# Will this change to a Trainium2 kernel pass its check?

The kernel runs 3 model parts in a row (qformer, siglip, santa) on the 8 cores of one Trainium2 chip. It is written with Tile and Bass and kept as a source tree under src/, which a build step joins into one file. The check builds it, runs it in the instruction-level simulator with the race detector on, and compares the outputs with a reference. The source before the change passes.

## The change

~~~diff
--- a/src/common/exchange.py
+++ b/src/common/exchange.py
@@ -23,9 +23,19 @@
                 self.cc.remote_dma(dst, src, remote_sem=self.slots[name], **route)
             total = len(sends) * bin(route["dma_engine_mask"]).count("1")
         self.cc.wait_inc(self.slots[name], total, acquire=list(self.posts[name]))
+    def to_half(self, name, sends):
+        slot = self.slots[name]
+        for arm in self.kit.tc.SwitchCoreId([mybir.EngineType.Pool], n=NODE):
+            rank = arm.logical % CORES
+            for other in range(rank % 2, CORES, 2):
+                for dst, src in sends(rank // 2):
+                    self.cc.remote_dma(dst, src, remote_sem=slot, **self.route(arm.logical, arm.logical - rank + other))
+            arrivals = [(len(sends(o // 2)), self.route(o, rank)["dma_engine_mask"]) for o in range(rank % 2, CORES, 2)]
+            total = sum(n * bin(mask).count("1") for n, mask in arrivals)
+            self.cc.wait_inc(slot, total, acquire=list(self.posts[name]))
     def to_first(self, name, sends):
         slot = self.slots[name]
-        masks = {rank: self.route(8 * 0 + rank, 0)["dma_engine_mask"] for rank in range(CORES)}
+        masks = {rank: self.route(rank, 0)["dma_engine_mask"] for rank in range(CORES)}
         for arm in self.kit.tc.SwitchCoreId([mybir.EngineType.Pool], n=NODE):
             rank = arm.logical % CORES
             for dst, src in sends(rank):
--- a/src/common/stream.py
+++ b/src/common/stream.py
@@ -21,6 +21,9 @@
                         s.wait("sp", (line, s.count[line]))
                     marks.append(s.mark(line, kit.sp.dma_start(dst, src), 16))
                 s.keep(marks, tensor)
+    def pause(self, gate):
+        with section(self.kit, "pause"):
+            self.kit.sp.wait_ge(self.kit.lines.gate, gate)
 def small(s, line, queue, loads):
     for _, dst, src in loads:
         mark = s.mark(line, s.engines[queue].dma_start(dst, src), 16)
--- a/src/qformer/close.py
+++ b/src/qformer/close.py
@@ -27,13 +27,13 @@
     for h in range(2):
         marks.append(copy(s, "dve", plan.mixT[h * 64 : (h + 1) * 64, 4:6, :], thirds[:, here, h, :, :].squeeze(1)))
     return marks
-def project(s, plan, banks, w, picked):
+def project(s, plan, banks, mix, w, picked=None):
     marks = []
     for i, at in enumerate(CHUNKS):
         out = s.kit.f32(banks[i])[:, : c.CHUNK]
-        pairs = [(plan.mixT[:, t, :], w[:, t, at]) for t in range(K)]
-        chain(s, out, pairs[:4], [picked[0]], start=False, stop=False)
-        marks.append(chain(s, out, pairs[4:], picked[1:], start=False))
+        pairs = [(mix[:, t, :], w[:, t, at]) for t in range(K)]
+        chain(s, out, pairs[:4], picked[:1] if picked else (), start=False, stop=False)
+        marks.append(chain(s, out, pairs[4:], picked[1:] if picked else (), start=False))
     return marks
 def norm(s, plan, banks, turn_banks, projected, out, columns, fill=None):
     kit, stats = s.kit, plan.stats.view(2, 128)
--- a/src/qformer/fold.py
+++ b/src/qformer/fold.py
@@ -1,4 +1,3 @@
-from src.common.matmul import copy, flips
 from src.common.norm import normalize, statistics
 from src.qformer import config as c
 from src.qformer.close import CHUNKS
@@ -16,13 +15,9 @@
     for i, at in enumerate(CHUNKS):
         done.append(s.op("dve", [centred[i], root], call, plan.y0[:, at], plan.rows[:, at], stats.rs, plan.b_m[:, at], alu.mult, alu.add))
     return marks[0], done
-def hand_over(s, plan, bank, eps, rows):
+def hand_over(s, plan, eps, rows):
     first, second = plan.y0[:, CHUNKS[0]], plan.y0[:, CHUNKS[1]]
     stats = plan.stats.view(3, 32)
     root, _ = statistics(s, stats, [first, second, first], eps, [[rows[0]], [rows[1]], []])
-    ready = normalize(s, "dve", stats, plan.xn0[:, :], plan.y0[:, :], [root])
-    out = s.kit.bf16(bank)[:, : c.TILES * 32]
-    moves = [(out[:, t * 32 : (t + 1) * 32], plan.xn0[:, t * 128 : (t + 1) * 128]) for t in range(c.TILES)]
-    flipped = flips(s, moves, [ready])
-    return copy(s, "dve", plan.xn0T[:, :], out, [flipped])
+    return normalize(s, "dve", stats, plan.xn0[:, :], plan.y0[:, :], [root])
 
--- a/src/qformer/layer.py
+++ b/src/qformer/layer.py
@@ -47,12 +47,18 @@
         s.rest(plan.memT, plan.w_ck, plan.b_ck, plan.norm_a, plan.norm_a16)
     wires.swap("keys", source.key_swap(plan))
 def first_close(kit, plan, wires, stream):
-    with section(kit, "first_close") as s:
-        rows = (0, 1)
-        close.residual(s, plan, rows, plan.b_o, rows=plan.x)
+    rows = (0, 1)
+    with section(kit, "first_pick") as s:
+        done = close.residual(s, plan, rows, plan.b_o, rows=plan.x)
         picked = close.pick(s, plan, plan.all1_a, plan.all1_b)
         gate = s.gate(picked[0])
-        projected = close.project(s, plan, rows, plan.w_o, picked)
+        s.keep([done], plan.x, plan.b_o)
+        s.banks([done], *rows)
+        s.keep(picked, plan.mixT)
+        s.rest(plan.all1_a, plan.all1_b, kit.consts.eye, kit.consts.ones)
+    stream.batch("w_v of siglip", gate)
+    with section(kit, "first_close") as s:
+        projected = close.project(s, plan, rows, plan.mixT, plan.w_o)
         evacs = []
         def fill():
             evacs.extend(source.values(s, plan, m, bank, engine) for m, bank, engine in ((0, 4, "act"), (2, 5, "dve")))
@@ -65,10 +71,12 @@
         s.banks([normed[2]], 6)
         s.banks([normed[5]], 3)
         s.banks([normed[2], normed[5]], 0, 1)
-        s.rest(plan.x, plan.all1_a, plan.all1_b, plan.mixT, plan.xn, plan.w_o, plan.w_cv, plan.memT, plan.b_o)
-        s.rest(plan.norm_a, *plan.stats.tensors, *kit.consts.close)
-    stream.batch("w_v of siglip", gate)
+        s.rest(plan.mixT, plan.xn, plan.w_o, plan.w_cv, plan.memT)
+        s.rest(plan.norm_a, *plan.stats.tensors, kit.consts.eye, kit.consts.power)
     wires.swap("values", source.value_swap(plan))
+def to_half(plan):
+    third = lambda g: slice(g % 2 * 64, g % 2 * 64 + 64)
+    return lambda g: [(plan.mixT2[:, g, :], plan.mix2_a[:, :]), (plan.mixT2[third(g), 4 + g // 2, :], plan.mix2_b[:, :])]
 def cross_attention(kit, plan, wires):
     with section(kit, "cross_attention") as s:
         s.op("pool", (), kit.pool.tensor_copy, plan.norm_c[:, :, :], plan.norm_c16[:, :, :])
@@ -96,7 +104,7 @@
         s.banks([turned[2]], 4)
         s.rest(plan.x1T, plan.w_cq, plan.cq_a, plan.cq_b, plan.ck_a, plan.ck_b, plan.cv, plan.cp, plan.cpT)
         s.rest(plan.b_cq, plan.b_cv, plan.norm_c, plan.norm_c16, *plan.soft.tensors, kit.consts.eye, kit.consts.zeros, kit.consts.spill)
-    wires.post("mix2", [gather(plan.all2_a[:, :, :], plan.mix2_a[:, :], ROWS), gather(plan.all2_b[:, :, :], plan.mix2_b[:, :], ROWS)])
+    wires.to_half("mix2", to_half(plan))
 def feed_forward(kit, plan, wires, stream, pack):
     consts = kit.consts
     with section(kit, "feed_forward") as s:
@@ -106,9 +114,8 @@
         sums, banks = (4, 7), (5, 6, 0, 1, 2, 3)
         mlp.start(s, plan, sums)
         warm(s, 12, 3)
-        picked = close.pick(s, plan, plan.all2_a, plan.all2_b)
-        gate = s.gate(picked[0])
-        projected = close.project(s, plan, rows, plan.w_co, picked)
+        projected = close.project(s, plan, rows, plan.mixT2, plan.w_co)
+        gate = s.gate(projected[0])
         normed = close.norm(s, plan, rows, (2, 3), projected, plan.x2T, plan.norm_c, lambda: warm(s, 14, 5))
         hid = [mlp.up(s, plan, pack, 0, banks[0], normed), mlp.up(s, plan, pack, 1, banks[1])]
         mlp.residual(s, plan, sums)
@@ -123,7 +130,7 @@
         s.banks([out[0]], 4)
         s.banks([out[1]], 7)
         s.banks([hid[5]], 5, 6, 0, 1, 3)
-        s.rest(plan.x1T, plan.x2T, plan.all2_a, plan.all2_b, plan.mixT, plan.xn, plan.w_co, plan.w_up, plan.w_down, plan.hid)
+        s.rest(plan.x1T, plan.x2T, plan.mixT2, plan.xn, plan.w_co, plan.w_up, plan.w_down, plan.hid)
         s.rest(plan.b_co, plan.b_down, pack.cols, plan.norm_c, *plan.stats.tensors, *consts.close, *consts.quarter)
         s.rest(consts.zeros, consts.spill)
         s.banks([hid[5]], 2)
@@ -135,15 +142,16 @@
         warm(s, 10, 0)
         summed, rows = fold.rows(s, plan, (5, 6))
         gate = s.gate(summed)
-        warm(s, 16, 1)
-        done = fold.hand_over(s, plan, 0, after.EPS, rows)
+        warm(s, 20, 1)
+        done = fold.hand_over(s, plan, after.EPS, rows)
         s.keep(rows, plan.y0)
-        s.keep([done], plan.xn0T)
+        s.keep([done], plan.xn0)
         s.banks([done], 0, 1, 5, 6)
-        s.rest(plan.parts, plan.rows, plan.y0, plan.xn0, plan.g_m, plan.b_m, *plan.stats.tensors[:4])
-        s.rest(consts.fold, consts.eye, consts.power, consts.zeros)
+        s.rest(plan.parts, plan.rows, plan.y0, plan.g_m, plan.b_m, *plan.stats.tensors[:4])
+        s.rest(consts.fold, consts.power, consts.zeros)
     stream.batch("w_down b of siglip", gate)
-    wires.post("xn0", [gather(plan.all_xn0T[:, :, :], plan.xn0T[:, :], ROWS)])
+    wires.post("xn0", [gather(plan.all_xn0[:, :, :], plan.xn0[:, :], "R (t r) n -> S (R r) t n", t=2)])
+def rows_out(kit, plan, wires):
     wires.post("y0", [gather(plan.all_y0[:, :, :], plan.y0[:, :], "R (t r) n -> S (R r) t n", t=2)])
 def output(kit, plan):
     rows = kit.outs[0][:, :].rearrange("(t p) n -> p t n", t=2)
--- a/src/qformer/plan.py
+++ b/src/qformer/plan.py
@@ -56,7 +56,7 @@
                 "cq_b": bf(64, c.HALF),
             },
         ).values()
-        self.rows, self.xn0 = lay("act", {"rows0": ([32, c.DIM], F32), "xn0": bf(32, c.DIM)}, at=12288).values()
+        (self.rows,) = lay("act", {"rows0": ([32, c.DIM], F32)}, at=12288).values()
         self.wire(kit)
         self.vectors(kit)
     def wire(self, kit):
@@ -70,12 +70,11 @@
                 "all1_b": bf(64, 8, c.HALF),
                 "mix2_a": bf(128, c.HALF),
                 "mix2_b": bf(64, c.HALF),
-                "all2_a": bf(128, 8, c.HALF),
-                "all2_b": bf(64, 8, c.HALF),
+                "mixT2": bf(128, c.TILES, c.HALF),
                 "part": bf(128, c.DIM),
                 "parts": bf(128, c.DIM),
-                "xn0T": bf(128, c.TILES * 32),
-                "all_xn0T": bf(128, 8, c.TILES * 32),
+                "xn0": bf(32, c.DIM),
+                "all_xn0": bf(128, 2, c.DIM),
                 "y0": bf(32, c.DIM),
                 "all_y0": bf(128, 2, c.DIM),
             },
@@ -87,10 +86,9 @@
             "keys": [self.ck_a[:, 1, :], self.ck_b[:, 1, :]],
             "values": [self.cv[:, 4:8, :]],
             "mix1": [self.all1_a[:, :, :], self.all1_b[:, :, :]],
-            "mix2": [self.all2_a[:, :, :], self.all2_b[:, :, :]],
+            "mix2": [self.mixT2[:, :, :]],
             "parts": [self.parts[:, :]],
-            "xn0": [self.all_xn0T[:, :, :]],
-            "y0": [self.all_y0[:, :, :]],
+            "xn0": [self.all_xn0[:, :, :]],
         }
     def vectors(self, kit):
         row = lambda n: ([1, n], BF16)
--- a/src/santa/attention.py
+++ b/src/santa/attention.py
@@ -15,17 +15,20 @@
         marks.append(copy(s, engine, plan.kT[:, 3 * n : 3 * n + 3, : c.PAST], bank, [done]))
     return marks
 def spread(s, plan):
-    kit = s.kit
-    arrived = plan.q_in[:, :, :].rearrange("p R (h m i) -> p i m R h", h=2, i=2)
+    kit, thin = s.kit, c.THIN
+    part = lambda at: plan.received[:, :, c.COLS + at : c.COLS + at + thin]
+    row = copy(s, "act", plan.k_row[:, :].rearrange("p (R n) -> p R n", R=8), part(0))
+    values = part(thin).unsqueeze(1).to_broadcast([c.BLOCK, c.BLOCK, 8, thin])
+    v_out = copy(s, "pool", plan.v[NEW, :, 2, :].rearrange("p b (R n) -> p b R n", R=8), values)
+    heads = kit.bf16(3)[:, : c.HEADS * c.BLOCK]
+    cuts = [(heads[:, g * c.BLOCK : (g + 1) * c.BLOCK], plan.received[:, g // 2, g % 2 * 128 : g % 2 * 128 + 128]) for g in range(16)]
+    flipped = flips(s, cuts)
+    turned = kit.bf16(4)[:, : c.BLOCK]
+    key = flips(s, [(turned, plan.k_row[:, :])], [row])
+    by_pair = heads.rearrange("p (g m i) -> p i m g", g=c.HEADS, i=2)
     for i in range(2):
-        out = plan.q[:, i::2, 16 * i : 16 * i + 16].rearrange("p m (R h) -> p m R h", h=2)
-        q_out = copy(s, "dve", out, arrived[:, i, :, :, :])
-    row = copy(s, "dve", plan.k_row[:, :].rearrange("p (R n) -> p R n", R=8), plan.kv_in[:, :, : c.THIN])
-    turned = kit.bf16(4)[:, : c.BLOCK]
-    flipped = flips(s, [(turned, plan.k_row[:, :])], [row])
-    k_out = copy(s, "dve", plan.kT[:, :, c.PAST :], turned.unsqueeze(1).to_broadcast([128, c.BLOCK, c.BLOCK]), [flipped])
-    values = plan.kv_in[:, :, c.THIN :].unsqueeze(1).to_broadcast([c.BLOCK, c.BLOCK, 8, c.THIN])
-    v_out = copy(s, "pool", plan.v[NEW, :, 2, :].rearrange("p b (R n) -> p b R n", R=8), values)
+        q_out = copy(s, "dve", plan.q[:, i::2, 16 * i : 16 * i + 16], by_pair[:, i, :, :], [flipped], scale=c.SCALE)
+    k_out = copy(s, "dve", plan.kT[:, :, c.PAST :], turned.unsqueeze(1).to_broadcast([128, c.BLOCK, c.BLOCK]), [key])
     return q_out, k_out, v_out
 def scores(s, plan, spread_marks):
     kit, marks = s.kit, []
--- a/src/santa/layer.py
+++ b/src/santa/layer.py
@@ -10,31 +10,30 @@
         warm(s, 6, 4)
         project.start(s, plan)
         arrived = project.arrive(s, plan, received)
-        q_out, kv_out = project.project(s, plan, arrived)
-        s.keep([q_out], plan.q_out)
-        s.keep([kv_out], plan.kv_out)
+        sent = project.project(s, plan, arrived)
+        s.keep([sent], plan.sent)
         s.keep([blank], plan.q)
         s.banks(keys, 0, 1)
-        s.banks([q_out], 2, 4)
-        s.banks([kv_out], 3)
-        s.rest(received, plan.hT, plan.w_q, plan.w_kv, plan.b_kv, plan.k, plan.kT, plan.pack.cols)
+        s.banks([sent], 2, 4, 5, 6)
+        s.rest(received, plan.hT, plan.w, plan.b, plan.k, plan.kT, plan.pack.cols)
         s.rest(kit.consts.eye, kit.consts.ones, kit.consts.zeros)
-    wires.post("q", [scatter(plan.q_in[:, :, :], plan.q_out[:, :, :], "R p S n -> S p R n")])
-    wires.post("kv", [scatter(plan.kv_in[:, :, :], plan.kv_out[:, :], "R (S b) n -> S b R n")])
+    wires.post("qkv", [scatter(plan.received[:, :, :], plan.sent[:, :], "R (S b) n -> S b R n")])
 def attend(kit, plan, wires):
     with section(kit, "santa_attention") as s:
         warm(s, 10, 7)
         *ready, values = attention.spread(s, plan)
+        gate = s.gate(values)
         scored = attention.scores(s, plan, ready)
         warm(s, 8, 0)
         exps, last, mixed = attention.attend(s, plan, scored, values)
         s.keep([mixed], plan.mix)
-        s.banks([mixed], 0, 4)
+        s.banks([mixed], 0, 3, 4)
         s.banks([exps[1]], 5, 6)
         s.banks([last], 7)
-        s.rest(plan.q_in, plan.kv_in, plan.q, plan.k_row, plan.kT, plan.v, plan.p, plan.pT, plan.own, plan.far)
+        s.rest(plan.received, plan.q, plan.k_row, plan.kT, plan.v, plan.p, plan.pT, plan.own, plan.far)
         s.rest(*plan.soft.tensors, kit.consts.eye, kit.consts.zeros)
     wires.post("mix", [gather(plan.all_mix[:, :, :], plan.mix[:, :], ROWS)])
+    return gate
 def finish(kit, plan, wires, x):
     with section(kit, "santa_close") as s:
         close.residual(s, plan, x)
--- a/src/santa/loads.py
+++ b/src/santa/loads.py
@@ -7,16 +7,18 @@
         tile = lambda j, n: past[:, 0, j * 128 : j * 128 + n, :].rearrange("b s e -> s b e")
         parts = [(dst[:, :, j, :], tile(j, 128)) for j in range(2)]
         yield f"{name} of santa", dst, [*parts, (dst[0:64, :, 2, :], tile(2, 64))]
-    yield by_rows("w_q of santa", plan.w_q, ins["santa_w_q"])
-    rows = lambda name: ins["santa_" + name].rearrange("(k p) n -> p k n", p=128)
-    parts = [(plan.w_kv[:, :, i * c.THIN : (i + 1) * c.THIN], rows(name)) for i, name in enumerate(("w_k", "w_v"))]
-    yield "w_kv of santa", plan.w_kv, parts
+    parts, at = [], 0
+    for name in ("w_q", "w_k", "w_v"):
+        src = ins["santa_" + name].rearrange("(k p) n -> p k n", p=128)
+        parts.append((plan.w[:, :, at : at + src.shape[2]], src))
+        at += src.shape[2]
+    yield "w_qkv of santa", plan.w, parts
     yield by_rows("w_o of santa", plan.w_o, ins["santa_w_o"])
 def late_vectors(kit, plan):
     ins, pack = kit.ins, plan.pack
-    for name in ("g_a", "b_a", "b_q"):
+    for name in ("g_a", "b_a"):
         yield from pack.load_flat(name + " of santa", ins["santa_" + name])
     yield row(plan.b_o, ins["santa_b_o"])
-    for i, name in enumerate(("b_k", "b_v")):
-        yield row(plan.b_kv, ins["santa_" + name], at=i * c.THIN)
+    for name, at in (("b_q", 0), ("b_k", c.COLS), ("b_v", c.COLS + c.THIN)):
+        yield row(plan.b, ins["santa_" + name], at=at)
 
--- a/src/santa/plan.py
+++ b/src/santa/plan.py
@@ -6,7 +6,7 @@
         bf = lambda *shape: (list(shape), BF16)
         lay = kit.line_up
         for name, tensor in {
-            **lay("a4", {"t_w_q": bf(128, c.TILES, c.COLS), "t_w_kv": bf(128, c.TILES, 2 * c.THIN)}),
+            **lay("a4", {"t_w": bf(128, c.TILES, c.COLS + 2 * c.THIN)}),
             **lay("a3", {"t_k": bf(128, c.BLOCK, 3, 128), "t_v": bf(128, c.BLOCK, 3, 128)}),
             **lay("act", {"t_kT": bf(128, c.BLOCK, c.KEYS), "t_w_o": bf(128, c.TILES, c.COLS)}),
             **lay("kv", {"t_hT": bf(128, c.TILES, c.ROWS), "t_q": bf(128, c.BLOCK, 32), "k_row": bf(c.BLOCK, 128)}),
@@ -14,10 +14,8 @@
             **lay(
                 "wire",
                 {
-                    "t_q_out": bf(128, 8, 24),
-                    "t_q_in": bf(128, 8, 24),
-                    "t_kv_out": bf(c.ROWS, 2 * c.THIN),
-                    "t_kv_in": bf(c.BLOCK, 8, 2 * c.THIN),
+                    "t_sent": bf(c.ROWS, c.COLS + 2 * c.THIN),
+                    "received": bf(c.BLOCK, 8, c.COLS + 2 * c.THIN),
                     "t_mix": bf(128, c.HEADS * c.BLOCK),
                     "t_all_mix": bf(128, 8, c.HEADS * c.BLOCK),
                     "t_y2": bf(c.ROWS, c.COLS),
@@ -28,14 +26,14 @@
         }.items():
             setattr(self, name.removeprefix("t_"), tensor)
         self.pack = pack
-        rows = {"b_kv": bf(1, 2 * c.THIN), "t_b_o": bf(1, c.COLS)}
+        rows = {"t_b": bf(1, c.COLS + 2 * c.THIN), "t_b_o": bf(1, c.COLS)}
         rows |= {"own": bf(2, 32), "far": bf(2, 6, c.BLOCK), "own32": ([2, 32], F32), "far32": ([2, 6, c.BLOCK], F32)}
-        self.b_kv, self.b_o, self.own, self.far, self.own32, self.far32 = lay("vec", rows, vec_at).values()
-        self.soft = Soft(kit, "sa", "vec", vec_at + 1344, 128, 2)
-    def posts(self):
+        self.b, self.b_o, self.own, self.far, self.own32, self.far32 = lay("vec", rows, vec_at).values()
+        self.soft = Soft(kit, "sa", "vec", vec_at + 1856, 128, 2)
+    def posts(self, before):
         return {
-            "q": [self.q_in[:, :, :]],
-            "kv": [self.kv_in[:, :, :]],
+            "y1": [before.all_y1[:, :, :, :]],
+            "qkv": [self.received[:, :, :]],
             "mix": [self.all_mix[:, :, :]],
             "y2": [self.all_y2[:, :, :]],
         }
--- a/src/santa/project.py
+++ b/src/santa/project.py
@@ -1,27 +1,25 @@
-from src.common.matmul import add_col, affine_col, chain, copy
+from src.common.matmul import affine_col, chain, copy, flips
 from src.santa import config as c
+BANKS = (4, 5, 6)
+ORDER = (0, 3, 1, 2, 4, 9, 10, 5, 11, 6, 12, 7, 8, 13, 15, 14)
+def start(s, plan):
+    out, n = s.kit.f32(2)[: c.ROWS, : c.COLS + 2 * c.THIN], c.ROWS
+    s.op("pe", (), s.kit.pe.matmul, out, s.kit.consts.ones[:, :n], plan.b[:, :], start=True, stop=False)
 def arrive(s, plan, received):
-    grouped = received[:, 0:6, :].rearrange("p R (k r) -> p k R r", k=c.ONCE_TILES)
-    marks = []
-    for t in range(c.TILES):
-        engine = ("dve", "act", "dve", "pool")[t % 4]
-        out = plan.hT[:, t, :].rearrange("p (R r) -> p R r", r=16)
+    kit, marks = s.kit, {}
+    spot = lambda t: kit.bf16(BANKS[t // 3])[:, t % 3 * 128 : t % 3 * 128 + c.ROWS]
+    rows = slice(0, c.ROWS)
+    flipped = [
+        flips(s, [(spot(t), received[rows, t * 128 : (t + 1) * 128]) for t in range(3 * n, 3 * n + 3)]) for n in range(3)
+    ]
+    for t in ORDER:
+        once = t % c.ONCE_TILES
         cols = plan.pack.col("g_a of santa", t), plan.pack.col("b_a of santa", t)
-        marks.append(affine_col(s, engine, out, grouped[:, t % c.ONCE_TILES, :, :], *cols))
+        engine = ("dve", "act", "dve")[once // 3]
+        marks[t] = affine_col(s, engine, plan.hT[:, t, :], spot(once), *cols, [flipped[once // 3]])
     return marks
-def start(s, plan):
-    out = s.kit.f32(3)[: c.ROWS, : 2 * c.THIN]
-    s.op("pe", (), s.kit.pe.matmul, out, s.kit.consts.ones[:, : c.ROWS], plan.b_kv[:, :], start=True, stop=False)
 def project(s, plan, arrived):
-    kit = s.kit
-    q, kv = kit.f32(2), kit.f32(3)[: c.ROWS, : 2 * c.THIN]
-    for h in range(c.OWN):
-        cols, at = slice(h * c.HEAD, (h + 1) * c.HEAD), slice(h * c.ROWS, (h + 1) * c.ROWS)
-        q_done = chain(s, q[:, at], [(plan.w_q[:, t, cols], plan.hT[:, t, :]) for t in range(c.TILES)], each=arrived)
-    kv_done = chain(s, kv, [(plan.hT[:, t, :], plan.w_kv[:, t, :]) for t in range(c.TILES)], start=False)
-    for h in range(c.OWN):
-        at = q[:, h * c.ROWS : (h + 1) * c.ROWS].rearrange("p (s b) -> p s b", b=c.BLOCK)
-        out = plan.q_out[:, :, h * c.BLOCK : (h + 1) * c.BLOCK]
-        q_out = add_col(s, "dve", out, at, plan.pack.col("b_q of santa", h), [q_done], scale=c.SCALE)
-    return q_out, copy(s, "act", plan.kv_out[:, :], kv, [kv_done])
+    out = s.kit.f32(2)[: c.ROWS, : c.COLS + 2 * c.THIN]
+    done = chain(s, out, [(plan.hT[:, t, :], plan.w[:, t, :]) for t in ORDER], start=False, each=[arrived[t] for t in ORDER])
+    return copy(s, "dve", plan.sent[:, :], out, [done])
 
--- a/src/schedule.py
+++ b/src/schedule.py
@@ -32,7 +32,7 @@
         stream = Stream(kit, loads)
         wires = Exchange(kit, one.posts())
         start(kit, one, two, three)
-        stream.batch("w_cq")
+        stream.batch("w_o")
         qformer.self_attention(kit, one, wires)
         qformer.source_keys(kit, one, wires)
         qformer.first_close(kit, one, wires, stream)
@@ -40,16 +40,19 @@
         qformer.feed_forward(kit, one, wires, stream, two.pack)
         qformer.hand_over(kit, one, wires, stream)
         wires.close()
+        wires = Exchange(kit, two.posts(one))
+        qformer.rows_out(kit, one, wires)
+        siglip.attend(kit, two, wires, stream, one.all_xn0)
         qformer.output(kit, one)
-        wires = Exchange(kit, two.posts())
-        siglip.attend(kit, two, wires, stream, one.all_xn0T)
         siglip.feed_forward(kit, two, wires, stream, one.all_y0)
         siglip.hand_over(kit, two, wires, three)
         wires.close()
+        wires = Exchange(kit, three.posts(two))
+        siglip.rows_out(kit, two, wires)
+        santa.columns(kit, three, wires, two.all_xn3)
+        gate = santa.attend(kit, three, wires)
+        stream.pause(gate)
         siglip.output(kit, two)
-        wires = Exchange(kit, three.posts())
-        santa.columns(kit, three, wires, two.all_xn3T)
-        santa.attend(kit, three, wires)
         santa.finish(kit, three, wires, two.x2_cols)
         wires.close()
         santa.output(kit, three)
--- a/src/siglip/attention.py
+++ b/src/siglip/attention.py
@@ -4,13 +4,16 @@
 DIMS = slice(0, c.HEAD)
 UNITS = [(h, i) for h in range(c.HEADS) for i in range(2)]
 def arrive(s, plan, received):
-    grouped = received[:, :, :].rearrange("p R (k t r) -> p k t R r", k=c.ONCE_TILES, t=2)
-    marks = []
+    kit, flipped, marks = s.kit, [], []
+    banks = (0, 5, 6, 7, 3, 4)
+    for t, bank in enumerate(banks):
+        spots = kit.bf16(bank)[:, 0:256]
+        cut = slice(t * 128, (t + 1) * 128)
+        flipped.append(flips(s, [(spots[:, i * 128 : (i + 1) * 128], received[:, i, cut]) for i in range(2)]))
     for t in range(c.TILES):
-        engine = ("dve", "act")[t % 2]
-        out = plan.hT[:, t, :].rearrange("p (t R r) -> p t R r", t=2, r=16)
+        once, engine = t % c.ONCE_TILES, ("dve", "act")[t % 2]
         cols = plan.pack.col("g_a", t), plan.pack.col("b_a", t)
-        marks.append(affine_col(s, engine, out, grouped[:, t % c.ONCE_TILES, :, :, :], *cols))
+        marks.append(affine_col(s, engine, plan.hT[:, t, :], kit.bf16(banks[once])[:, 0:256], *cols, [flipped[once]]))
     return marks
 def project(s, plan, arrived):
     kit, pack = s.kit, plan.pack
@@ -22,7 +25,7 @@
     q_out = [add_col(s, "dve", plan.q[:, h, :], q[:, h * 256 : (h + 1) * 256], pack.col("b_q", h, DIMS), [q_done], c.SCALE) for h in range(2)]
     k_out = []
     for h, engine in enumerate(("act", "dve")):
-        done = chain(s, k[h], pairs(plan.w_k, h))
+        done = chain(s, k[h], pairs(plan.w_k, h), arrived[-2:])
         k_out.append(add_col(s, engine, plan.k[:, h, :], k[h], pack.col("b_k", h, DIMS), [done]))
     rows = lambda i: [(plan.hT[:, t, i * 128 : (i + 1) * 128], plan.w_v[:, t, :]) for t in range(c.TILES)]
     chain(s, v[:, 0 : c.COLS], rows(0))
--- a/src/siglip/config.py
+++ b/src/siglip/config.py
@@ -21,7 +21,6 @@
     "b_v thin": 1,
     "b_up": 6,
     **dict.fromkeys(("g_a of santa", "b_a of santa"), 16),
-    "b_q of santa": 2,
 }
 def hidden(m):
     return min(128, HIDDEN - m * 128)
--- a/src/siglip/fold.py
+++ b/src/siglip/fold.py
@@ -1,4 +1,4 @@
-from src.common.matmul import copy, flips
+from src.common.matmul import copy
 from src.common.norm import finish_statistics, normalize
 from src.siglip import config as c
 from src.siglip.close import CHUNKS
@@ -13,7 +13,7 @@
 def widen(s, plan, rows):
     copy(s, "pool", plan.y1_wide[:, : c.DIM], plan.y1[0:16, :], rows)
     return copy(s, "pool", plan.y1_wide[:, c.DIM :], plan.y1[0:16, :TWICE])
-def hand_over(s, plan, bank, eps, rows):
+def hand_over(s, plan, eps, rows):
     kit, stats = s.kit, plan.stats.view(5, 16)
     st, cuts = stats.st, (0, 448, TWICE, c.DIM)
     for i in range(3):
@@ -21,9 +21,5 @@
         seen = s.op("dve", rows, kit.dve.bn_stats, entry, chunk)
     again = s.op("dve", [seen], kit.dve.tensor_copy, st[:, 0:12], st[:, 12:24])
     root = finish_statistics(s, stats, eps, again)
-    ready = normalize(s, "dve", stats, plan.xnt[:, :], plan.y1[0:16, :], [root])
-    out = kit.bf16(bank)[:, : c.TILES * 16]
-    moves = [(out[:, t * 16 : (t + 1) * 16], plan.xnt[:, t * 128 : (t + 1) * 128]) for t in range(c.TILES)]
-    flipped = flips(s, moves, [ready])
-    return copy(s, "dve", plan.xn3T[:, :], out, [flipped])
+    return normalize(s, "dve", stats, plan.xn3[:, :], plan.y1[0:16, :], [root])
 
--- a/src/siglip/layer.py
+++ b/src/siglip/layer.py
@@ -59,18 +59,19 @@
         keys = keys_ahead.past_keys(s, next_plan, (0, 1), (6, 7), "act")
         rows = fold.rows(s, plan, (3, 4, 2))
         warm(s, 16, 0)
-        done = fold.hand_over(s, plan, 5, after.EPS, rows)
+        done = fold.hand_over(s, plan, after.EPS, rows)
         wide = fold.widen(s, plan, rows)
-        s.keep([done], plan.xn3T)
+        s.keep([done], plan.xn3)
         s.keep(rows, plan.y1)
         s.keep([wide], plan.y1_wide)
         s.banks(rows, 3, 4, 2)
-        s.banks([done], 5, 0)
+        s.banks([done], 0)
         s.banks(keys, 6, 7)
-        s.rest(plan.parts, plan.y1, plan.xnt, next_plan.k, next_plan.kT, *plan.stats.tensors[:4])
+        s.rest(plan.parts, plan.y1, next_plan.k, next_plan.kT, *plan.stats.tensors[:4])
         s.rest(kit.consts.fold, kit.consts.eye, kit.consts.power, kit.consts.zeros)
-    wires.post("xn3", [gather(plan.all_xn3T[:, :, :], plan.xn3T[:, :], "R p n -> S p R n")])
+    wires.post("xn3", [gather(plan.all_xn3[:, :], plan.xn3[:, :], "R r n -> S (R r) n")])
     wires.post("cols3", [scatter(plan.x2_cols[:, :], plan.y1_wide[:, :], "R r (S n) -> S (R r) n")])
+def rows_out(kit, plan, wires):
     wires.post("y1", [gather(plan.all_y1[:, :, :, :], plan.y1[:, :], "R (t r) n -> S t R r n", t=2)])
 def output(kit, plan):
     kit.sp.dma_start(kit.outs[1][:, :], plan.all_y1[:, :, :, :].rearrange("t R r n -> (t R r) n"))
--- a/src/siglip/plan.py
+++ b/src/siglip/plan.py
@@ -24,10 +24,10 @@
                 },
             ),
             **lay("kv", {"s_xn": bf(128, c.DIM), "hmT": bf(128, c.TILES, c.HALF), "s_hid": bf(128, c.HIDDEN_TILES, c.HALF)}),
-            **lay("row", {"x": bf(128, c.ONCE), "x1": bf(128, c.DIM), "s_xnt": bf(16, c.DIM)}),
+            **lay("row", {"x": bf(128, c.ONCE), "x1": bf(128, c.DIM)}),
             **lay("wire", {"s_mix_a": bf(128, 8, c.HALF), "s_mix_b": bf(64, 8, c.HALF), "s_all_a": bf(128, 8, c.HALF),
                            "s_all_b": bf(128, c.HALF), "s_part": bf(128, c.DIM), "s_parts": bf(128, c.DIM)}, at=20352),
-            **lay("wire", {"xn3T": bf(128, c.TILES * 16), "all_xn3T": bf(128, 8, c.TILES * 16), "x2_cols": bf(128, 256),
+            **lay("wire", {"xn3": bf(16, c.DIM), "all_xn3": bf(128, c.DIM), "x2_cols": bf(128, 256),
                            "y1_wide": bf(16, 2048), "y1": bf(32, c.DIM)}),
         }.items():
             setattr(self, name.removeprefix("s_"), tensor)
@@ -39,12 +39,12 @@
         self.soft = Soft(kit, "ss", "vec", at, 128, 4)
         self.stats = Stats(kit, "sn", "vec", at + Soft.size(4), 128, 6)
         self.end = at + Soft.size(4) + Stats.size(6)
-    def posts(self):
+    def posts(self, before):
         return {
+            "y0": [before.all_y0[:, :, :]],
             "mix3": [self.all_a[:, :, :], self.all_b[:, :]],
             "parts3": [self.parts[:, :]],
-            "xn3": [self.all_xn3T[:, :, :]],
+            "xn3": [self.all_xn3[:, :]],
             "cols3": [self.x2_cols[:, :]],
-            "y1": [self.all_y1[:, :, :, :]],
         }
 
~~~

## Review

The diff moves the gate in first_close and inserts stream.batch("w_v of siglip", gate) between two sections, and changes the first stop of the stream from "w_cq" to "w_o". In src/common/stream.py, touched by the hunk that adds pause, how does batch order its loads, which queue does it use, and what does it wait on?

~~~text
$ cat -n src/common/stream.py | sed -n '1,60p'
1	from src.common.order import RING, section
2	class Stream:
3	    def __init__(self, kit, loads):
4	        self.kit, self.todo, self.turn = kit, list(loads), 0
5	    def batch(self, until, gate=None):
6	        kit = self.kit
7	        with section(kit, "stream") as s:
8	            if gate is not None:
9	                kit.sp.wait_ge(kit.lines.gate, gate)
10	            name = None
11	            while name != until:
12	                name, tensor, parts = self.todo.pop(0)
13	                if name.startswith("vec"):
14	                    small(s, name, "sp", parts)
15	                    continue
16	                marks = []
17	                for dst, src in parts:
18	                    line = f"load{self.turn % RING}"
19	                    self.turn += 1
20	                    if s.count.get(line):
21	                        s.wait("sp", (line, s.count[line]))
22	                    marks.append(s.mark(line, kit.sp.dma_start(dst, src), 16))
23	                s.keep(marks, tensor)
24	def small(s, line, queue, loads):
25	    for _, dst, src in loads:
26	        mark = s.mark(line, s.engines[queue].dma_start(dst, src), 16)
27	    s.keep([mark], *{id(tensor): tensor for tensor, _, _ in loads}.values())
28	def by_rows(name, tensor, src):
29	    return name, tensor, [(tensor[:, :, :], src.rearrange("(k p) n -> p k n", p=128))]
30	def by_blocks(name, tensor, src):
31	    return name, tensor, [(tensor[:, :, :], src.rearrange("(p k) n -> p k n", p=128))]
32	def row(tensor, src, at=0):
33	    rows, n = tensor.shape[0], src.shape[0]
34	    src = src.unsqueeze(0)
35	    return tensor, tensor[:, at : at + n], src if rows == 1 else src.to_broadcast([rows, n])
~~~

Lines 8 to 23 of src/common/stream.py answer: batch pops loads in list order on the sp engine until the named one, waits for the gate once at its head, then for the previous count of the same load line. With the first stop changed from "w_cq" to "w_o", which loads now fall behind the gate of first_close? The load list in src/qformer/loads.py is read for this.

~~~text
$ cat -n src/qformer/loads.py | sed -n '1,60p'
1	from src.common.stream import by_blocks, by_rows, row
2	from src.qformer import config as c
3	def early_vectors(kit, plan):
4	    ins = kit.ins
5	    rows = lambda *names: [row(getattr(plan, name), ins["qformer_" + name]) for name in names]
6	    cols = [part for name in ("b_v", "b_ck") for part in head_columns(getattr(plan, name), ins["qformer_" + name])]
7	    return rows("b_q", "b_k"), [*cols, *rows("b_o"), *columns(ins, plan.norm_a16, "a")]
8	def source(kit, plan):
9	    ins = kit.ins
10	    load = lambda order, name: order(name, getattr(plan, name), ins["qformer_" + name])
11	    mem = ins["qformer_mem"]
12	    yield "x", plan.xs, [(plan.xs[:, :, :], ins["qformer_x"].rearrange("(i p) n -> p i n", p=128))]
13	    yield from (load(by_blocks, name) for name in ("w_k", "w_q", "w_v"))
14	    yield "mem", plan.mem, [(plan.mem[:, i, :], mem[i * 128 : (i + 1) * 128, :]) for i in range(4)]
15	    yield load(by_blocks, "w_ck")
16	    yield "w_o", plan.w_o, mix_rows(plan.w_o, ins["qformer_w_o"])
17	    yield load(by_blocks, "w_cv")
18	    yield load(by_blocks, "w_cq")
19	    yield "w_co", plan.w_co, mix_rows(plan.w_co, ins["qformer_w_co"])
20	    yield load(by_blocks, "w_up")
21	    yield load(by_rows, "w_down")
22	def middle_vectors(kit, plan):
23	    for name in ("b_cq", "b_cv"):
24	        yield from head_columns(getattr(plan, name), kit.ins["qformer_" + name])
25	def late_vectors(kit, plan, pack):
26	    ins = kit.ins
27	    yield from pack.load_flat("b_up", ins["qformer_b_up"])
28	    for name in ("b_co", "b_down", "g_m", "b_m"):
29	        yield row(getattr(plan, name), ins["qformer_" + name])
30	    yield from columns(ins, plan.norm_c16, "c")
31	def head_columns(tensor, src):
32	    return [(tensor, tensor[:, 0:1], src[0:128].unsqueeze(1)), (tensor, tensor[0:64, 1:2], src[128:192].unsqueeze(1))]
33	def columns(ins, tensor, name):
34	    for i, kind in enumerate("gb"):
35	        yield tensor, tensor[:, i, :], ins[f"qformer_{kind}_{name}"].rearrange("(p k) -> p k", p=128)
36	def mix_rows(dst, src):
37	    grouped = src.rearrange("(g j) n -> j g n", j=c.COLS)
38	    pairs = src.rearrange("(j h r) n -> h r j n", h=2, r=c.COLS)
39	    return [
40	        (dst[:, 0:4, :], grouped[0:128, :, :]),
41	        (dst[0:64, 4:6, :], pairs[0, 128:192, :, :]),
42	        (dst[64:128, 4:6, :], pairs[1, 128:192, :, :]),
43	    ]
~~~

The first call of batch, whose stop the diff changes, and the calls of the layer functions stand in src/schedule.py, read next.

~~~text
$ cat -n src/schedule.py | sed -n '1,70p'
1	from concourse import mybir
2	from concourse.bass import ds
3	from src.common.arena import Arena
4	from src.common.consts import Consts
5	from src.common.exchange import Exchange
6	from src.common.kit import Kit
7	from src.common.order import section
8	from src.common.stream import Stream, small
9	from src.qformer import layer as qformer
10	from src.qformer.loads import early_vectors, middle_vectors
11	from src.qformer.loads import late_vectors as qformer_vectors
12	from src.qformer.loads import source as qformer_source
13	from src.qformer.plan import Plan as QformerPlan
14	from src.santa import layer as santa
15	from src.santa.loads import late_vectors as santa_vectors
16	from src.santa.loads import source as santa_source
17	from src.santa.plan import Plan as SantaPlan
18	from src.santa.plan import constants as santa_constants
19	from src.siglip import layer as siglip
20	from src.siglip.loads import late_vectors as siglip_vectors
21	from src.siglip.loads import source as siglip_source
22	from src.siglip.plan import Plan as SiglipPlan
23	def run(tc, ins, outs):
24	    with tc.nc.sbuf_tensor("slab", [128, Arena.total()], mybir.dt.uint8):
25	        kit = Kit(tc, ins, outs, tc.nc.sbuf_base - Arena.total())
26	        kit.consts = Consts(kit)
27	        one = QformerPlan(kit)
28	        two = SiglipPlan(kit, one.end)
29	        three = SantaPlan(kit, two.end, two.pack)
30	        vectors = [*qformer_vectors(kit, one, two.pack), *siglip_vectors(kit, two), *santa_vectors(kit, three)]
31	        loads = [*qformer_source(kit, one), ("vec2", None, vectors), *siglip_source(kit, two), *santa_source(kit, three)]
32	        stream = Stream(kit, loads)
33	        wires = Exchange(kit, one.posts())
34	        start(kit, one, two, three)
35	        stream.batch("w_cq")
36	        qformer.self_attention(kit, one, wires)
37	        qformer.source_keys(kit, one, wires)
38	        qformer.first_close(kit, one, wires, stream)
39	        qformer.cross_attention(kit, one, wires)
40	        qformer.feed_forward(kit, one, wires, stream, two.pack)
41	        qformer.hand_over(kit, one, wires, stream)
42	        wires.close()
43	        qformer.output(kit, one)
44	        wires = Exchange(kit, two.posts())
45	        siglip.attend(kit, two, wires, stream, one.all_xn0T)
46	        siglip.feed_forward(kit, two, wires, stream, one.all_y0)
47	        siglip.hand_over(kit, two, wires, three)
48	        wires.close()
49	        siglip.output(kit, two)
50	        wires = Exchange(kit, three.posts())
51	        santa.columns(kit, three, wires, two.all_xn3T)
52	        santa.attend(kit, three, wires)
53	        santa.finish(kit, three, wires, two.x2_cols)
54	        wires.close()
55	        santa.output(kit, three)
56	def start(kit, one, two, three):
57	    with section(kit, "start") as s:
58	        read = s.op("dve", (), kit.dve.memset, three.own32[:, ds(kit.half["dve"], 1)], 0.0)
59	        first, rest = early_vectors(kit, one)
60	        small(s, "vec0", "act", first)
61	        small(s, "vec1", "act", [*rest, *middle_vectors(kit, one)])
62	        kit.consts.build(s)
63	        two.pack.clear(s)
64	        blank = s.op("pool", (), kit.pool.memset, three.all_y2[:, :, :], 0.0)
65	        s.keep([blank], three.all_y2)
66	        s.wait("pool", read)
67	        santa_constants(s, three)
~~~

src/qformer/loads.py lines 16 to 18 and src/schedule.py lines 35 to 38 answer: w_cv and w_cq follow w_o, so both would move from the first, ungated batch into the batch "w_v of siglip" behind the gate of first_pick. Does anything in src/qformer/source.py read w_cv before that batch?

~~~text
$ cat -n src/qformer/source.py | sed -n '1,50p'
1	from src.common.matmul import add_col, chain, copy, flips
2	from src.qformer import config as c
3	K = c.SOURCE_TILES
4	LOW = slice(0, 64)
5	def turn(s, plan, m, bank, engine, after=()):
6	    spots = s.kit.bf16(bank).rearrange("p (k n) -> p k n", k=8)
7	    flipped = flips(s, [(spots[:, k, :], plan.mem[:, m, k::K]) for k in range(8)], after)
8	    return lambda: copy(s, engine, plan.memT[:, 0:8, m * 128 : (m + 1) * 128], spots, [flipped])
9	def turn_rest(s, plan, m, bank, engine, after=()):
10	    spots = s.kit.bf16(bank)[:, : 6 * 128].rearrange("p (k n) -> p k n", k=3)
11	    moves = [(spots[:, k, i * 128 : (i + 1) * 128], plan.mem[:, m + i, 8 + k :: K]) for i in range(2) for k in range(3)]
12	    flipped = flips(s, moves, after)
13	    return lambda: copy(s, engine, plan.memT[:, 8:11, m * 128 : (m + 2) * 128], spots, [flipped])
14	def keys(s, plan, banks):
15	    kit, marks = s.kit, []
16	    for bank, rows, cols, dst, bias, engine in (
17	        (banks[0], slice(0, 128), slice(0, 128), plan.ck_a, plan.b_ck[:, 0:1], "dve"),
18	        (banks[1], LOW, slice(128, 192), plan.ck_b, plan.b_ck[LOW, 1:2], "act"),
19	    ):
20	        out = kit.f32(bank)[rows, :]
21	        done = chain(s, out, [(plan.w_ck[:, t, cols], plan.memT[:, t, :]) for t in range(K)])
22	        marks.append(add_col(s, engine, dst[:, 0, :], out, bias, [done]))
23	    return marks
24	def values(s, plan, m, bank, engine):
25	    out = s.kit.f32(bank)
26	    for i in range(2):
27	        at = slice((m + i) * 128, (m + i + 1) * 128)
28	        done = chain(s, out[:, i * 192 : (i + 1) * 192], [(plan.memT[:, t, at], plan.w_cv[:, t, :]) for t in range(K)])
29	    rows = plan.cv[:, m : m + 2, :].rearrange("p i n -> p (i n)")
30	    return lambda: copy(s, engine, rows, out[:, 0:384], [done])
31	def key_swap(plan):
32	    return [(plan.ck_a[:, 1, :], plan.ck_a[:, 0, :]), (plan.ck_b[:, 1, :], plan.ck_b[:, 0, :])]
33	def value_swap(plan):
34	    return [(plan.cv[:, 4:8, :], plan.cv[:, 0:4, :])]
~~~

In src/qformer/layer.py, where the diff splits first_close into first_pick and first_close, in which order do the sections open?

~~~text
$ cat -n src/qformer/layer.py | sed -n '1,80p'
1	from src.common.exchange import gather, scatter
2	from src.common.matmul import preload, warm
3	from src.common.order import section
4	from src.qformer import close, cross, fold, mlp, selfattn, source
5	from src.siglip import config as after
6	ROWS = "R p n -> S p R n"
7	def self_attention(kit, plan, wires):
8	    consts = kit.consts
9	    with section(kit, "self_attention") as s:
10	        selfattn.biases(s, plan)
11	        warm(s, 12, 7)
12	        turned = selfattn.turn(s, plan)
13	        scores, v_0, v_1 = selfattn.project(s, plan, turned)
14	        evacs = [source.turn(s, plan, 0, 2, "act")]
15	        exps, v_1 = selfattn.soften(s, plan, scores, v_1)
16	        def fill(h):
17	            if h == 0:
18	                evacs.append(source.turn_rest(s, plan, 0, 3, "dve"))
19	            if h == 2:
20	                evacs.append(source.turn(s, plan, 1, 7, "dve"))
21	        marks, _, mixed = selfattn.mix(s, plan, exps, (v_0, v_1), fill)
22	        out = [evac() for evac in evacs]
23	        later = [
24	            source.turn(s, plan, 2, 4, "act"),
25	            source.turn(s, plan, 3, 0, "dve"),
26	            source.turn_rest(s, plan, 2, 5, "act"),
27	        ]
28	        out += [evac() for evac in later]
29	        for mark, bank in zip(out, (2, 3, 7, 4, 0, 5)):
30	            s.banks([mark], bank)
31	        s.keep([mixed[0]], plan.mix1_a)
32	        s.keep([mixed[1]], plan.mix1_b)
33	        s.banks([mixed[0]], 6)
34	        s.banks([mixed[1]], 1)
35	        s.keep([marks[2]], plan.xs, plan.x, plan.xqT, plan.xsT, plan.w_q, plan.w_k, plan.w_v, plan.q_a, plan.q_b, plan.k_a, plan.k_b)
36	        s.keep([marks[2]], plan.v, plan.p, plan.pT, plan.b_q, plan.b_k, plan.b_v)
37	        s.rest(plan.mem, plan.memT, *plan.soft.tensors, consts.eye, consts.ones, consts.zeros)
38	    wires.post("mix1", [gather(plan.all1_a[:, :, :], plan.mix1_a[:, :], ROWS), gather(plan.all1_b[:, :, :], plan.mix1_b[:, :], ROWS)])
39	def source_keys(kit, plan, wires):
40	    with section(kit, "source_keys") as s:
41	        a, b = source.keys(s, plan, (2, 7))
42	        s.op("pool", (), kit.pool.tensor_copy, plan.norm_a[:, :, :], plan.norm_a16[:, :, :])
43	        s.keep([a], plan.ck_a)
44	        s.keep([b], plan.ck_b)
45	        s.banks([a], 2)
46	        s.banks([b], 7)
47	        s.rest(plan.memT, plan.w_ck, plan.b_ck, plan.norm_a, plan.norm_a16)
48	    wires.swap("keys", source.key_swap(plan))
49	def first_close(kit, plan, wires, stream):
50	    with section(kit, "first_close") as s:
51	        rows = (0, 1)
52	        close.residual(s, plan, rows, plan.b_o, rows=plan.x)
53	        picked = close.pick(s, plan, plan.all1_a, plan.all1_b)
54	        gate = s.gate(picked[0])
55	        projected = close.project(s, plan, rows, plan.w_o, picked)
56	        evacs = []
57	        def fill():
58	            evacs.extend(source.values(s, plan, m, bank, engine) for m, bank, engine in ((0, 4, "act"), (2, 5, "dve")))
59	        normed = close.norm(s, plan, rows, (6, 3), projected, plan.x1T, plan.norm_a, fill)
60	        out = [evac() for evac in evacs]
61	        s.keep(out, plan.cv)
62	        s.banks(out[:1], 4)
63	        s.banks(out[1:], 5)
64	        s.keep([normed[2], normed[5]], plan.x1T)
65	        s.banks([normed[2]], 6)
66	        s.banks([normed[5]], 3)
67	        s.banks([normed[2], normed[5]], 0, 1)
68	        s.rest(plan.x, plan.all1_a, plan.all1_b, plan.mixT, plan.xn, plan.w_o, plan.w_cv, plan.memT, plan.b_o)
69	        s.rest(plan.norm_a, *plan.stats.tensors, *kit.consts.close)
70	    stream.batch("w_v of siglip", gate)
71	    wires.swap("values", source.value_swap(plan))
72	def cross_attention(kit, plan, wires):
73	    with section(kit, "cross_attention") as s:
74	        s.op("pool", (), kit.pool.tensor_copy, plan.norm_c[:, :, :], plan.norm_c16[:, :, :])
75	        asked = cross.queries(s, plan, 2, ())
76	        banks = (4, 5, 6, 7, 0, 1)
77	        scored = cross.scores(s, plan, banks, [asked[1]])
78	        warm(s, 10, 3)
79	        exps, turned = [], []
80	        for h in range(3):
~~~

src/common/stream.py line 1 imports section from src/common/order.py. How does section order its accesses against those before it, and what does gate do to the semaphore that the stream waits on?

~~~text
$ cat -n src/common/order.py | sed -n '1,80p'
1	from contextlib import contextmanager
2	ENGINES = ("pe", "act", "dve", "pool")
3	RING = 4
4	VECTORS = 3
5	class Lines:
6	    def __init__(self, tc):
7	        names = [*ENGINES, *(f"load{k}" for k in range(RING)), *(f"vec{k}" for k in range(VECTORS))]
8	        self.semaphores = {name: tc.alloc_semaphore(name) for name in names}
9	        self.gate, self.opened = tc.alloc_semaphore("gate"), 0
10	def whole(tensor):
11	    return tensor[tuple(slice(None) for _ in tensor.shape)]
12	class Section:
13	    def __init__(self, kit, lines, done):
14	        self.kit, self.lines, self.done = kit, lines, done
15	        self.count, self.reached = {}, {}
16	        self.engines = {"pe": kit.pe, "act": kit.act, "dve": kit.dve, "pool": kit.pool, "sp": kit.sp}
17	    def mark(self, line, ins, by=1):
18	        ins.then_inc(self.lines[line], by)
19	        self.count[line] = self.count.get(line, 0) + by
20	        return line, self.count[line]
21	    def wait(self, engine, *marks):
22	        for mark in marks:
23	            line, n = mark
24	            if self.reached.get((engine, line), 0) < n:
25	                self.engines[engine].wait_ge(self.lines[line], n)
26	                self.reached[engine, line] = n
27	    def op(self, engine, after, call, *args, **kwargs):
28	        self.wait(engine, *after)
29	        return self.mark(engine, call(*args, **kwargs))
30	    def gate(self, *marks):
31	        self.wait("pool", *marks)
32	        lines = self.kit.lines
33	        self.kit.pool.nop().then_inc(lines.gate, 1)
34	        lines.opened += 1
35	        return lines.opened
36	    def keep(self, marks, *tensors):
37	        for line, n in marks:
38	            self.done.setdefault((self.lines[line], n), []).extend(whole(t) for t in tensors)
39	    def rest(self, *tensors):
40	        self.keep([*self.count.items()], *tensors)
41	    def banks(self, marks, *numbers):
42	        self.keep(marks, *(self.kit.arena.banks[k] for k in numbers))
43	@contextmanager
44	def section(kit, name):
45	    done = {}
46	    with kit.tc.tile_critical(name=name, done=done):
47	        s = Section(kit, kit.lines.semaphores, done)
48	        yield s
49	        s.rest()
~~~

Source.py line 28 reads w_cv only in values, which layer.py line 58 calls inside first_close, after the moved batch. order.py lines 36 to 49 show that a section hands tiles over through done. The hazards are that the batch now writes ahead of first_close's reads of w_o, memT and mixT, that mixT2, xn0 and late y0 or y1 may overlap, the counts of to_half, and the retargeted gate. Where does src/qformer/plan.py place w_o, w_cv, memT, xn and mixT?

~~~text
$ cat -n src/qformer/plan.py | sed -n '1,80p'
1	from src.common.arena import BF16, F32
2	from src.common.norm import Stats
3	from src.common.softmax import Soft
4	from src.qformer import config as c
5	class Plan:
6	    def __init__(self, kit):
7	        bf = lambda *shape: (list(shape), BF16)
8	        lay = kit.line_up
9	        for name, tensor in lay(
10	            "act",
11	            {
12	                "xs": bf(128, 2, c.DIM),
13	                "x": bf(128, c.DIM),
14	                "xqT": bf(128, c.TILES, c.HALF),
15	                "w_q": bf(128, c.TILES, c.COLS),
16	                "w_k": bf(128, c.TILES, c.COLS),
17	                "w_v": bf(128, c.TILES, c.COLS),
18	                "xsT": bf(128, c.TILES, c.POSITIONS),
19	                "q_a": bf(128, c.HALF),
20	                "q_b": bf(64, c.HALF),
21	                "k_a": bf(128, c.POSITIONS),
22	                "k_b": bf(64, c.POSITIONS),
23	                "v": bf(128, 2, c.COLS),
24	                "p": bf(128, c.HEADS, c.POSITIONS),
25	                "pT": bf(128, c.HEADS * 2, c.HALF),
26	            },
27	        ).items():
28	            setattr(self, name, tensor)
29	        wide = {"cp": bf(128, c.HEADS, c.SOURCE), "cpT": bf(128, c.HEADS * 8, c.HALF)}
30	        self.cp, self.cpT = lay("act", wide, at=3 * c.DIM * 2).values()
31	        self.mem = kit.place("mem", "a0", 0, [128, 4, c.SOURCE_DIM])
32	        self.memT = kit.place("memT", "a1", 0, [128, c.SOURCE_TILES, c.OWN])
33	        self.w_ck, self.w_cv, self.w_o, self.w_co = lay(
34	            "a2",
35	            {
36	                "w_ck": bf(128, c.SOURCE_TILES, c.COLS),
37	                "w_cv": bf(128, c.SOURCE_TILES, c.COLS),
38	                "w_o": bf(128, c.TILES, c.DIM),
39	                "w_co": bf(128, c.TILES, c.DIM),
40	            },
41	        ).values()
42	        self.w_up, self.w_down = lay("a3", {"w_up": bf(128, c.TILES, c.HIDDEN), "w_down": bf(128, c.TILES, c.DIM)}).values()
43	        self.ck_a, self.ck_b, self.cv = lay(
44	            "kv", {"ck_a": bf(128, 2, c.OWN), "ck_b": bf(64, 2, c.OWN), "cv": bf(128, 8, c.COLS)}
45	        ).values()
46	        self.w_cq, self.mixT, self.xn, self.x1T, self.x2T, self.hid, self.cq_a, self.cq_b = lay(
47	            "row",
48	            {
49	                "w_cq": bf(128, c.TILES, c.COLS),
50	                "mixT": bf(128, c.TILES, c.HALF),
51	                "xn": bf(128, c.DIM),
52	                "x1T": bf(128, c.TILES, c.HALF),
53	                "x2T": bf(128, c.TILES, c.HALF),
54	                "hid": bf(128, c.TILES, c.HALF),
55	                "cq_a": bf(128, c.HALF),
56	                "cq_b": bf(64, c.HALF),
57	            },
58	        ).values()
59	        self.rows, self.xn0 = lay("act", {"rows0": ([32, c.DIM], F32), "xn0": bf(32, c.DIM)}, at=12288).values()
60	        self.wire(kit)
61	        self.vectors(kit)
62	    def wire(self, kit):
63	        bf = lambda *shape: (list(shape), BF16)
64	        placed = kit.line_up(
65	            "wire",
66	            {
67	                "mix1_a": bf(128, c.HALF),
68	                "mix1_b": bf(64, c.HALF),
69	                "all1_a": bf(128, 8, c.HALF),
70	                "all1_b": bf(64, 8, c.HALF),
71	                "mix2_a": bf(128, c.HALF),
72	                "mix2_b": bf(64, c.HALF),
73	                "all2_a": bf(128, 8, c.HALF),
74	                "all2_b": bf(64, 8, c.HALF),
75	                "part": bf(128, c.DIM),
76	                "parts": bf(128, c.DIM),
77	                "xn0T": bf(128, c.TILES * 32),
78	                "all_xn0T": bf(128, 8, c.TILES * 32),
79	                "y0": bf(32, c.DIM),
80	                "all_y0": bf(128, 2, c.DIM),
~~~

src/qformer/plan.py lines 31 to 42 answer: mem lies in region a0, memT in a1, w_ck, w_cv, w_o and w_co in a2. The moved batch reads on to "w_v of siglip" (diff, first_close), and memT is still read in source.py line 28 afterwards. Which tiles does src put into regions a0 to a4?

~~~text
$ grep -rnE '"(a[0-4]|wire)"|(yield|load|for name).*siglip|by_(rows|blocks)\(f?"|"s_w_|batch\(|"(w_q|w_k|w_v|w_o|w_up a|w_up|w_down a)"' src
src/schedule.py:20:from src.siglip.loads import late_vectors as siglip_vectors
src/schedule.py:21:from src.siglip.loads import source as siglip_source
src/schedule.py:31:        loads = [*qformer_source(kit, one), ("vec2", None, vectors), *siglip_source(kit, two), *santa_source(kit, three)]
src/schedule.py:35:        stream.batch("w_cq")
src/common/arena.py:7:    "a0": 22528,
src/common/arena.py:8:    "a1": 22528,
src/common/arena.py:9:    "a2": 26880,
src/common/arena.py:10:    "a3": 18432,
src/common/arena.py:11:    "a4": 9216,
src/common/arena.py:14:    "wire": 33792,
src/common/stream.py:5:    def batch(self, until, gate=None):
src/qformer/layer.py:70:    stream.batch("w_v of siglip", gate)
src/qformer/layer.py:130:    stream.batch("w_down a of siglip", gate)
src/qformer/layer.py:145:    stream.batch("w_down b of siglip", gate)
src/qformer/plan.py:15:                "w_q": bf(128, c.TILES, c.COLS),
src/qformer/plan.py:16:                "w_k": bf(128, c.TILES, c.COLS),
src/qformer/plan.py:17:                "w_v": bf(128, c.TILES, c.COLS),
src/qformer/plan.py:31:        self.mem = kit.place("mem", "a0", 0, [128, 4, c.SOURCE_DIM])
src/qformer/plan.py:32:        self.memT = kit.place("memT", "a1", 0, [128, c.SOURCE_TILES, c.OWN])
src/qformer/plan.py:34:            "a2",
src/qformer/plan.py:38:                "w_o": bf(128, c.TILES, c.DIM),
src/qformer/plan.py:42:        self.w_up, self.w_down = lay("a3", {"w_up": bf(128, c.TILES, c.HIDDEN), "w_down": bf(128, c.TILES, c.DIM)}).values()
src/qformer/plan.py:65:            "wire",
src/qformer/loads.py:13:    yield from (load(by_blocks, name) for name in ("w_k", "w_q", "w_v"))
src/qformer/loads.py:16:    yield "w_o", plan.w_o, mix_rows(plan.w_o, ins["qformer_w_o"])
src/qformer/loads.py:20:    yield load(by_blocks, "w_up")
src/santa/plan.py:9:            **lay("a4", {"t_w_q": bf(128, c.TILES, c.COLS), "t_w_kv": bf(128, c.TILES, 2 * c.THIN)}),
src/santa/plan.py:10:            **lay("a3", {"t_k": bf(128, c.BLOCK, 3, 128), "t_v": bf(128, c.BLOCK, 3, 128)}),
src/santa/plan.py:15:                "wire",
src/santa/loads.py:10:    yield by_rows("w_q of santa", plan.w_q, ins["santa_w_q"])
src/santa/loads.py:12:    parts = [(plan.w_kv[:, :, i * c.THIN : (i + 1) * c.THIN], rows(name)) for i, name in enumerate(("w_k", "w_v"))]
src/santa/loads.py:14:    yield by_rows("w_o of santa", plan.w_o, ins["santa_w_o"])
src/siglip/layer.py:25:    stream.batch("w_o of siglip", gate)
src/siglip/layer.py:55:    stream.batch("w_o of santa", gate)
src/siglip/plan.py:11:            **lay("a4", {f"w_{n}": bf(128, c.TILES, c.COLS) for n in "qkv"}),
src/siglip/plan.py:12:            **lay("a2", {"s_w_o": bf(128, c.TILES, c.DIM)}),
src/siglip/plan.py:13:            **lay("a1", {"s_w_up": bf(128, c.TILES, c.HIDDEN)}),
src/siglip/plan.py:14:            **lay("a0", {"s_w_down": bf(128, c.HIDDEN_TILES, c.DIM)}),
src/siglip/plan.py:28:            **lay("wire", {"s_mix_a": bf(128, 8, c.HALF), "s_mix_b": bf(64, 8, c.HALF), "s_all_a": bf(128, 8, c.HALF),
src/siglip/plan.py:30:            **lay("wire", {"xn3T": bf(128, c.TILES * 16), "all_xn3T": bf(128, 8, c.TILES * 16), "x2_cols": bf(128, 256),
(50 lines in all)
~~~

The grep shows siglip w_q, w_k and w_v in a4 (src/siglip/plan.py line 11), w_o in a2, w_up in a1 and w_down in a0; 10 of 50 lines were cut, and the siglip load order stays open. to_half, the late y0 and y1 posts and the acquire lists rest on src/common/exchange.py from the diff: who increments the slots, and what keeps a remote write behind the receiver's reads?

~~~text
$ cat -n src/common/exchange.py | sed -n '1,80p'
1	from concourse import mybir
2	from concourse.libnrt import PhysicalAddress, get_dma_mask_from_physical, logical_to_physical_core_id
3	from src.common.mesh import CORES
4	GROUP = [list(range(CORES))]
5	NODE = 128
6	class Exchange:
7	    def __init__(self, kit, posts):
8	        self.kit, self.posts = kit, posts
9	        shared = [ap for aps in posts.values() for ap in aps]
10	        self.context = kit.tc.collective(replica_groups=GROUP, shared_outs=shared, sems=len(posts))
11	        self.cc = self.context.__enter__()
12	        self.slots = dict(zip(posts, self.cc.sems, strict=True))
13	    def post(self, name, sends):
14	        total = 0
15	        for kind, dst, src, pattern, sizes in sends:
16	            form = {kind: pattern, "sizes": sizes}
17	            total += self.cc.remote_dma_broadcast_einops(dst, src, remote_sem=self.slots[name], **form)
18	        self.cc.wait_inc(self.slots[name], total, acquire=list(self.posts[name]))
19	    def swap(self, name, sends):
20	        for arm in self.kit.tc.SwitchCoreId([mybir.EngineType.Pool], n=NODE):
21	            route = self.route(arm.logical, arm.logical ^ 1)
22	            for dst, src in sends:
23	                self.cc.remote_dma(dst, src, remote_sem=self.slots[name], **route)
24	            total = len(sends) * bin(route["dma_engine_mask"]).count("1")
25	        self.cc.wait_inc(self.slots[name], total, acquire=list(self.posts[name]))
26	    def to_first(self, name, sends):
27	        slot = self.slots[name]
28	        masks = {rank: self.route(8 * 0 + rank, 0)["dma_engine_mask"] for rank in range(CORES)}
29	        for arm in self.kit.tc.SwitchCoreId([mybir.EngineType.Pool], n=NODE):
30	            rank = arm.logical % CORES
31	            for dst, src in sends(rank):
32	                self.cc.remote_dma(dst, src, remote_sem=slot, **self.route(arm.logical, arm.logical - rank))
33	            if rank == 0:
34	                total = sum(len(sends(r)) * bin(masks[r]).count("1") for r in range(CORES))
35	                self.cc.wait_inc(slot, total, acquire=list(self.posts[name]))
36	    @staticmethod
37	    def route(here, there):
38	        source, target = logical_to_physical_core_id(here), logical_to_physical_core_id(there)
39	        address = PhysicalAddress.from_phys(target)
40	        mask = get_dma_mask_from_physical(source, target)
41	        return {"pid": address.pnc, "routing_id": address.rid, "dma_engine_mask": mask}
42	    def close(self):
43	        self.context.__exit__(None, None, None)
44	def gather(dst, src, pattern, **sizes):
45	    return "repeat", dst, src, pattern, sizes
46	def scatter(dst, src, pattern, **sizes):
47	    return "rearrange", dst, src, pattern, sizes
~~~

src/common/exchange.py answers: line 12 gives every posted name its own semaphore, post calls wait_inc at line 18 with the acquire list, and line 10 passes the posted tiles as shared_outs. By the diff, y1 is posted after the third Exchange is constructed. Where does src/santa/plan.py, changed in the diff, place mix and all_mix in wire?

~~~text
$ cat -n src/santa/plan.py | sed -n '1,60p'
1	from src.common.arena import BF16, F32
2	from src.common.softmax import Soft
3	from src.santa import config as c
4	class Plan:
5	    def __init__(self, kit, vec_at, pack):
6	        bf = lambda *shape: (list(shape), BF16)
7	        lay = kit.line_up
8	        for name, tensor in {
9	            **lay("a4", {"t_w_q": bf(128, c.TILES, c.COLS), "t_w_kv": bf(128, c.TILES, 2 * c.THIN)}),
10	            **lay("a3", {"t_k": bf(128, c.BLOCK, 3, 128), "t_v": bf(128, c.BLOCK, 3, 128)}),
11	            **lay("act", {"t_kT": bf(128, c.BLOCK, c.KEYS), "t_w_o": bf(128, c.TILES, c.COLS)}),
12	            **lay("kv", {"t_hT": bf(128, c.TILES, c.ROWS), "t_q": bf(128, c.BLOCK, 32), "k_row": bf(c.BLOCK, 128)}),
13	            **lay("row", {"t_p": bf(128, 2, c.KEYS), "t_pT": bf(128, 3, c.BLOCK * c.HEADS)}),
14	            **lay(
15	                "wire",
16	                {
17	                    "t_q_out": bf(128, 8, 24),
18	                    "t_q_in": bf(128, 8, 24),
19	                    "t_kv_out": bf(c.ROWS, 2 * c.THIN),
20	                    "t_kv_in": bf(c.BLOCK, 8, 2 * c.THIN),
21	                    "t_mix": bf(128, c.HEADS * c.BLOCK),
22	                    "t_all_mix": bf(128, 8, c.HEADS * c.BLOCK),
23	                    "t_y2": bf(c.ROWS, c.COLS),
24	                },
25	                at=20352,
26	            ),
27	            **lay("out", {"t_all_y2": bf(c.ROWS, 8, c.COLS)}),
28	        }.items():
29	            setattr(self, name.removeprefix("t_"), tensor)
30	        self.pack = pack
31	        rows = {"b_kv": bf(1, 2 * c.THIN), "t_b_o": bf(1, c.COLS)}
32	        rows |= {"own": bf(2, 32), "far": bf(2, 6, c.BLOCK), "own32": ([2, 32], F32), "far32": ([2, 6, c.BLOCK], F32)}
33	        self.b_kv, self.b_o, self.own, self.far, self.own32, self.far32 = lay("vec", rows, vec_at).values()
34	        self.soft = Soft(kit, "sa", "vec", vec_at + 1344, 128, 2)
35	    def posts(self):
36	        return {
37	            "q": [self.q_in[:, :, :]],
38	            "kv": [self.kv_in[:, :, :]],
39	            "mix": [self.all_mix[:, :, :]],
40	            "y2": [self.all_y2[:, :, :]],
41	        }
42	def constants(s, plan):
43	    pool, unlike = s.kit.pool, s.kit.ALU.not_equal
44	    own, far = plan.own32[:, :].rearrange("p (j g) -> p j g", j=2), plan.far32[:, :, :]
45	    made = []
46	    for tensor, start, fill, pattern in ((own, 0.0, 1.0, [[-1, 2], [0, 16]]), (far, c.FAR, 0.0, [[2, 6], [-1, c.BLOCK]])):
47	        blank = s.op("pool", (), pool.memset, tensor, start)
48	        select = {"out": tensor, "in_": tensor, "compare_op": unlike, "fill": fill, "base": 0, "pattern": pattern}
49	        made.append(s.op("pool", [blank], pool.affine_select, **select, channel_multiplier=1))
50	    s.op("pool", [made[0]], pool.tensor_copy, plan.own[:, :], plan.own32[:, :])
51	    done = s.op("pool", [made[1]], pool.tensor_copy, plan.far[:, :, :], far)
52	    s.keep([done], plan.own, plan.far, plan.own32, plan.far32)
~~~

src/santa/plan.py lines 14 to 26 answer: the santa wire tiles start at 20352, and the diff adds sent and received to that lay; y1 is the last tile of a siglip lay in wire that is given no at. The order of stores in mixT2 must equal what pick built, and first_pick needs a mark from residual. In src/qformer/close.py, which half does pick select, how is mixT ordered, and what does residual return?

~~~text
$ cat -n src/qformer/close.py | sed -n '1,60p'
1	from concourse.bass import ds
2	from src.common.matmul import affine_col, chain, copy, flips
3	from src.common.norm import normalize, shift, statistics
4	from src.qformer import config as c
5	K = c.TILES
6	CHUNKS = [slice(i * c.CHUNK, (i + 1) * c.CHUNK) for i in range(2)]
7	def residual(s, plan, banks, bias, rows=None, turned=None, after=()):
8	    kit = s.kit
9	    s.wait("pe", *after)
10	    for i, at in enumerate(CHUNKS):
11	        out = kit.f32(banks[i])[:, : c.CHUNK]
12	        kit.pe.matmul(out, kit.consts.ones[:, :128], bias[:, at], start=True, stop=False)
13	        if rows is not None:
14	            ins = kit.pe.matmul(out, kit.consts.eye[:, :], rows[:, at], start=False, stop=False)
15	        else:
16	            ins = turn_back(kit, out, turned, kit.consts.eye, i)
17	    return s.mark("pe", ins)
18	def turn_back(kit, out, turned, eye, i):
19	    for t in range(K):
20	        ins = kit.pe.matmul(out[:, t::K], turned[:, t, :], eye[:, 64 * i : 64 * i + 64], start=False, stop=False)
21	    return ins
22	def pick(s, plan, all_a, all_b):
23	    here = ds(s.kit.half["dve"], 1)
24	    pairs = all_a[:, :, :].rearrange("p (g t) n -> p t g n", t=2)[:, here, :, :].squeeze(1)
25	    marks = [copy(s, "dve", plan.mixT[:, 0:4, :], pairs)]
26	    thirds = all_b[:, :, :].rearrange("p (j h t) n -> p t h j n", t=2, h=2)
27	    for h in range(2):
28	        marks.append(copy(s, "dve", plan.mixT[h * 64 : (h + 1) * 64, 4:6, :], thirds[:, here, h, :, :].squeeze(1)))
29	    return marks
30	def project(s, plan, banks, w, picked):
31	    marks = []
32	    for i, at in enumerate(CHUNKS):
33	        out = s.kit.f32(banks[i])[:, : c.CHUNK]
34	        pairs = [(plan.mixT[:, t, :], w[:, t, at]) for t in range(K)]
35	        chain(s, out, pairs[:4], [picked[0]], start=False, stop=False)
36	        marks.append(chain(s, out, pairs[4:], picked[1:], start=False))
37	    return marks
38	def norm(s, plan, banks, turn_banks, projected, out, columns, fill=None):
39	    kit, stats = s.kit, plan.stats.view(2, 128)
40	    chunks = [kit.f32(bank)[:, : c.CHUNK] for bank in banks]
41	    root, _ = statistics(s, stats, chunks, c.EPS, [[m] for m in projected])
42	    shifted = shift(s, stats, root)
43	    ready = [
44	        normalize(s, "dve", stats, plan.xn[:, CHUNKS[0]], chunks[0], [root]),
45	        normalize(s, "act", stats, plan.xn[:, CHUNKS[1]], chunks[1], [shifted]),
46	    ]
47	    if fill:
48	        fill()
49	    marks = []
50	    for i, engine in enumerate(("dve", "act")):
51	        bank = kit.bf16(turn_banks[i])
52	        spots = [bank[:, t * 128 : (t + 1) * 128] for t in range(3)]
53	        flipped = flips(s, [(spots[t], plan.xn[:, 3 * i + t :: K]) for t in range(3)], ready)
54	        for t in range(3):
55	            k = slice(3 * i + t, 3 * i + t + 1)
56	            gain, bias = columns[:, 0, k], columns[:, 1, k]
57	            marks.append(affine_col(s, engine, out[:, 3 * i + t, :], spots[t], gain, bias, [flipped]))
58	    return marks
~~~

src/qformer/close.py answers: pick takes rank 2g plus half (lines 23 to 28), the layout to_half writes when half is rank modulo 2, and residual returns a mark. Still open are the siglip load order up to w_v against memT, half, the scale argument of copy, the places of y1 and all_y1, and the vec size. What do the definition lines across src show for these?

~~~text
$ grep -rnE 'yield .*(plan|siglip)|def (copy|flips|size)\(|"(vec|out|row|y1_wide|all_y1)":|all_y1.*bf|half\[?.* = |self\.half|lay\("(vec|out)"|line_up\("vec|self\.end =|^ +close = |\.close =|banks? = \(|f32\([0-9]\)|"w_. of siglip"' src
src/common/norm.py:11:    def size(chunks):
src/common/kit.py:17:        self.half = {engine: getattr(self, engine).partition_id() % 2 for engine in ("dve",)}
src/common/arena.py:5:    "vec": 23552,
src/common/arena.py:13:    "row": 11264,
src/common/arena.py:15:    "out": 4096,
src/common/consts.py:23:        self.close = (self.ones, self.eye, self.power)
src/common/vectors.py:13:    def size(rows):
src/common/matmul.py:12:def flips(s, moves, after=()):
src/common/matmul.py:40:def copy(s, engine, out, in_, after=(), scale=None):
src/common/softmax.py:12:    def size(n):
src/qformer/selfattn.py:19:    spread(s, kit.f32(2)[:, 0:128], plan.b_q[:, A], 128)
src/qformer/selfattn.py:20:    spread(s, kit.f32(2)[LOW, 128:256], plan.b_q[:, B], 128, start=False)
src/qformer/selfattn.py:21:    spread(s, kit.f32(3)[:, 0:256], plan.b_k[:, A], 256)
src/qformer/selfattn.py:22:    spread(s, kit.f32(4)[LOW, 0:256], plan.b_k[:, B], 256)
src/qformer/selfattn.py:24:    half = s.kit.half["dve"]
src/qformer/selfattn.py:29:    q, k_a, k_b = kit.f32(2), kit.f32(3)[:, 0:256], kit.f32(4)[LOW, 0:256]
src/qformer/selfattn.py:77:    a, b = kit.f32(6), kit.f32(1)
src/qformer/layer.py:70:    stream.batch("w_v of siglip", gate)
src/qformer/layer.py:76:        banks = (4, 5, 6, 7, 0, 1)
src/qformer/layer.py:106:        sums, banks = (4, 7), (5, 6, 0, 1, 2, 3)
src/qformer/plan.py:104:        for name, tensor in kit.line_up("vec", items, at).items():
src/qformer/plan.py:109:        self.end = at + Soft.size(12) + Stats.size(3)
src/qformer/loads.py:12:    yield "x", plan.xs, [(plan.xs[:, :, :], ins["qformer_x"].rearrange("(i p) n -> p i n", p=128))]
src/qformer/loads.py:14:    yield "mem", plan.mem, [(plan.mem[:, i, :], mem[i * 128 : (i + 1) * 128, :]) for i in range(4)]
src/qformer/loads.py:16:    yield "w_o", plan.w_o, mix_rows(plan.w_o, ins["qformer_w_o"])
src/qformer/loads.py:19:    yield "w_co", plan.w_co, mix_rows(plan.w_co, ins["qformer_w_co"])
src/qformer/loads.py:24:        yield from head_columns(getattr(plan, name), kit.ins["qformer_" + name])
src/qformer/loads.py:29:        yield row(getattr(plan, name), ins["qformer_" + name])
src/qformer/loads.py:30:    yield from columns(ins, plan.norm_c16, "c")
src/santa/close.py:5:    out = kit.f32(1)[rows, : c.COLS]
src/santa/close.py:9:    out = s.kit.f32(1)[: c.ROWS, : c.COLS]
src/santa/project.py:13:    out = s.kit.f32(3)[: c.ROWS, : 2 * c.THIN]
src/santa/project.py:17:    q, kv = kit.f32(2), kit.f32(3)[: c.ROWS, : 2 * c.THIN]
src/santa/plan.py:27:            **lay("out", {"t_all_y2": bf(c.ROWS, 8, c.COLS)}),
src/santa/plan.py:33:        self.b_kv, self.b_o, self.own, self.far, self.own32, self.far32 = lay("vec", rows, vec_at).values()
src/santa/plan.py:48:        select = {"out": tensor, "in_": tensor, "compare_op": unlike, "fill": fill, "base": 0, "pattern": pattern}
src/santa/attention.py:56:    out = kit.f32(0)[:, : 12 * 16]
src/santa/loads.py:10:    yield by_rows("w_q of santa", plan.w_q, ins["santa_w_q"])
src/santa/loads.py:13:    yield "w_kv of santa", plan.w_kv, parts
src/santa/loads.py:14:    yield by_rows("w_o of santa", plan.w_o, ins["santa_w_o"])
(60 lines in all)
~~~

The grep shows half as partition_id modulo 2 (kit.py line 17), copy with a scale argument (matmul.py line 40) and 23552 bytes of vec. It cut 20 of 60 lines and did not show the siglip load order, the place of all_y1 or the end of vec, so these stay open. Does the changed kernel pass when these are weighed as likely sound?

## Verdict

1. The first batch now stops at w_o, so w_cv and w_cq load behind first_pick's gate (loads.py 16-18, stream.py 8-23). source.py 28 alone, of the lines read, reads w_cv, in first_close after that batch. s.gate is given picked[0] alone, and no cycle is seen.
2. The batch now precedes the reads of w_o, memT and mixT. w_cv and w_co have their own places beside w_o in a2, w_up and w_down lie in a3, siglip w_q, w_k and w_v in a4. Siglip w_up shares a1 with memT; that it loads after w_v was not read. This weighs most and stays open, likely sound.
3. For mix2, to_half replaces all2 and pick. pick takes rank 2g plus half (close.py 23-28), half is partition_id modulo 2 (kit.py 17), and to_half fills the same tiles and partition halves. Its count sums the senders' masks, on the slot of mix2 alone (exchange.py 12).
4. y0 and y1 move to later exchanges with their own slots. The santa wire tiles start at 20352, above y1; the place of all_y1 was not read and is open.
5. The santa q, k and v rows keep the rank order; ORDER holds 0 to 15 once, and copy takes scale (matmul.py 40). The end of vec against 23552 and the siglip attention banks are open, likely sound.
6. Result: likely no hazard fires.

Forecast: passes.

## The check

~~~text
tile_stack_qformer_siglip_santa.py: 38 modules, 1725 lines
Relative error of output 0 in the simulator: 4.840e-03
Relative error of output 1 in the simulator: 5.903e-03
Relative error of output 2 in the simulator: 6.651e-03
1 passed
~~~

## What the pass rests on

The check passed, with relative errors 4.840e-03, 5.903e-03 and 6.651e-03, so the changed kernel is sound in the simulator; why is not shown. In src/santa/attention.py the diff makes spread transpose the received q into bank 3, beside the transpose of k_row into bank 4 that it already had. Which marks order these transposes before the copies that read them, and which engine writes and reads each?

~~~text
$ cat -n src/santa/attention.py | sed -n '1,60p'
1	from src.common.matmul import copy, flips
2	from src.common.softmax import expo, inverse, peak, share
3	from src.santa import config as c
4	LAST = slice(0, c.KEYS - 256)
5	NEW = slice(64, 64 + c.BLOCK)
6	def past_keys(s, plan, groups, banks, engine):
7	    marks = []
8	    for n, number in zip(groups, banks):
9	        bank = s.kit.bf16(number)[:, : 3 * c.PAST].rearrange("p (b s) -> p b s", b=3)
10	        moves = []
11	        for i in range(3):
12	            moves += [(bank[:, i, j * 128 : (j + 1) * 128], plan.k[:, 3 * n + i, j, :]) for j in range(2)]
13	            moves.append((bank[:, i, 256:320], plan.k[0:64, 3 * n + i, 2, :]))
14	        done = flips(s, moves)
15	        marks.append(copy(s, engine, plan.kT[:, 3 * n : 3 * n + 3, : c.PAST], bank, [done]))
16	    return marks
17	def spread(s, plan):
18	    kit, thin = s.kit, c.THIN
19	    part = lambda at: plan.received[:, :, c.COLS + at : c.COLS + at + thin]
20	    row = copy(s, "act", plan.k_row[:, :].rearrange("p (R n) -> p R n", R=8), part(0))
21	    values = part(thin).unsqueeze(1).to_broadcast([c.BLOCK, c.BLOCK, 8, thin])
22	    v_out = copy(s, "pool", plan.v[NEW, :, 2, :].rearrange("p b (R n) -> p b R n", R=8), values)
23	    heads = kit.bf16(3)[:, : c.HEADS * c.BLOCK]
24	    cuts = [(heads[:, g * c.BLOCK : (g + 1) * c.BLOCK], plan.received[:, g // 2, g % 2 * 128 : g % 2 * 128 + 128]) for g in range(16)]
25	    flipped = flips(s, cuts)
26	    turned = kit.bf16(4)[:, : c.BLOCK]
27	    key = flips(s, [(turned, plan.k_row[:, :])], [row])
28	    by_pair = heads.rearrange("p (g m i) -> p i m g", g=c.HEADS, i=2)
29	    for i in range(2):
30	        q_out = copy(s, "dve", plan.q[:, i::2, 16 * i : 16 * i + 16], by_pair[:, i, :, :], [flipped], scale=c.SCALE)
31	    k_out = copy(s, "dve", plan.kT[:, :, c.PAST :], turned.unsqueeze(1).to_broadcast([128, c.BLOCK, c.BLOCK]), [key])
32	    return q_out, k_out, v_out
33	def scores(s, plan, spread_marks):
34	    kit, marks = s.kit, []
35	    for m in range(6):
36	        quad = slice(m % 4 * 32, m % 4 * 32 + 32)
37	        out = kit.f32((5, 6)[m // 4])[quad, : c.KEYS]
38	        s.wait("pe", *spread_marks)
39	        kit.pe.matmul(out, plan.q[:, 2 * m, :], plan.kT[:, 2 * m, :], start=True, stop=False)
40	        kit.pe.matmul(out, plan.q[:, 2 * m + 1, :], plan.kT[:, 2 * m + 1, :], start=False, stop=False)
41	        marks.append(s.op("pe", (), kit.pe.matmul, out[:, c.PAST :], plan.own[:, :], plan.far[:, m, :], start=False, stop=True))
42	    return marks[3], marks[5]
43	def attend(s, plan, scored, values):
44	    kit, soft = s.kit, plan.soft
45	    turned = kit.bf16(7)[:, : 3 * 192].rearrange("p (j n) -> p j n", j=3)
46	    parts = ((0, slice(0, 128)), (1, slice(0, 64)))
47	    at = [kit.f32((5, 6)[n])[rows, : c.KEYS] for n, rows in parts]
48	    tops = [peak(s, soft, slice(n, n + 1), at[n], [scored[n]], rows) for n, rows in parts]
49	    exps = [expo(s, soft, n, plan.p[rows, n, :], at[n], [tops[n]], rows=rows) for n, rows in parts]
50	    for n, rows in parts:
51	        p = plan.p[rows, n, :]
52	        done = inverse(s, soft, slice(n, n + 1), [exps[n]], rows)
53	        shared = share(s, "dve", soft, n, p, [done], rows)
54	        cols = slice(128 * n, 128 * n + rows.stop)
55	        moves = [(turned[:, j, cols], p[:, j * 128 : (j + 1) * 128]) for j in range(2)]
56	        flipped = flips(s, [*moves, (turned[LAST, 2, cols], p[:, 256 : c.KEYS])], [shared])
57	    first = copy(s, "dve", plan.pT[:, 0:2, :], turned[:, 0:2, :], [flipped])
58	    last = copy(s, "act", plan.pT[LAST, 2, :], turned[LAST, 2, :], [flipped, first])
59	    out = kit.f32(0)[:, : 12 * 16]
60	    s.wait("pe", last, values)
~~~

The marks of spread in src/santa/attention.py come from flips and copy. In src/common/matmul.py, which engine does flips run on, where does it place its wait, and what mark does it return?

~~~text
$ cat -n src/common/matmul.py | sed -n '1,60p'
1	from concourse import mybir
2	ALU = mybir.AluOpType
3	ACT = mybir.ActivationFunctionType
4	def chain(s, out, pairs, after=(), start=True, stop=True, each=None):
5	    s.wait("pe", *after)
6	    last = len(pairs) - 1
7	    for i, (lhs_t, rhs) in enumerate(pairs):
8	        if each:
9	            s.wait("pe", each[i])
10	        ins = s.kit.pe.matmul(out, lhs_t, rhs, start=start and i == 0, stop=stop and i == last)
11	    return s.mark("pe", ins)
12	def flips(s, moves, after=()):
13	    s.wait("pe", *after)
14	    eye = s.kit.consts.eye
15	    for out, in_ in moves:
16	        rows = in_.shape[0]
17	        ins = s.kit.pe.transpose(out, in_, eye[:rows, :rows])
18	    return s.mark("pe", ins)
19	def spread(s, out, row, n, start=True):
20	    return s.op("pe", (), s.kit.pe.matmul, out, row, s.kit.consts.ones[:, :n], start=start, stop=False)
21	def add_col(s, engine, out, in_, col, after=(), scale=None):
22	    if engine == "act":
23	        return s.op("act", after, s.kit.act.activation, out, in_, ACT.Identity, bias=col)
24	    call = s.engines[engine].tensor_scalar
25	    if scale is None:
26	        return s.op(engine, after, call, out, in_, col, None, ALU.add)
27	    return s.op(engine, after, call, out, in_, col, scale, ALU.add, ALU.mult)
28	def preload(s, func):
29	    spill = s.kit.consts.spill[:, :]
30	    return s.op("act", (), s.kit.act.activation, spill, s.kit.consts.zeros[:, 0:1], func)
31	def warm(s, n, bank):
32	    kit = s.kit
33	    for _ in range(n):
34	        ins = kit.pe.matmul(kit.f32(bank), kit.consts.zeros[:, :128], kit.consts.zeros[:, :], start=True, stop=True)
35	    return s.mark("pe", ins)
36	def affine_col(s, engine, out, in_, gain, bias, after=()):
37	    if engine == "act":
38	        return s.op("act", after, s.kit.act.activation, out, in_, ACT.Identity, bias=bias, scale=gain)
39	    return s.op(engine, after, s.engines[engine].tensor_scalar, out, in_, gain, bias, ALU.mult, ALU.add)
40	def copy(s, engine, out, in_, after=(), scale=None):
41	    if scale is not None and engine != "act":
42	        return s.op(engine, after, s.engines[engine].tensor_scalar, out, in_, scale, None, ALU.mult)
43	    if engine == "act":
44	        return s.op("act", after, s.kit.act.activation, out, in_, ACT.Copy, scale=1.0 if scale is None else scale)
45	    return s.op(engine, after, s.engines[engine].tensor_copy, out, in_)
~~~

src/common/matmul.py lines 12 to 18 answer: flips runs on pe, waits first and returns a pe mark; src/santa/attention.py line 30 has dve wait for flipped and line 31 for key. The key transpose into bank 4 follows the flipped mark on pe. Does the check catch the dve read of turned once line 31 waits only for flipped, a mark already reached?

In src/santa/attention.py the mark key from line 27 guards turned in bank 4: pe transposes k_row into it, and dve broadcasts it into plan.kT at line 31. The flipped mark is set on the last of the sixteen transposes of line 25, which stand earlier on pe, and dve has already waited for it at line 30. With key replaced by flipped, nothing that was read orders the pe write of turned before the dve read, so a data race should be reported there, even if the simulated times happen to leave the bytes right.

~~~diff
--- a/src/santa/attention.py
+++ b/src/santa/attention.py
@@ -28,7 +28,7 @@
     by_pair = heads.rearrange("p (g m i) -> p i m g", g=c.HEADS, i=2)
     for i in range(2):
         q_out = copy(s, "dve", plan.q[:, i::2, 16 * i : 16 * i + 16], by_pair[:, i, :, :], [flipped], scale=c.SCALE)
-    k_out = copy(s, "dve", plan.kT[:, :, c.PAST :], turned.unsqueeze(1).to_broadcast([128, c.BLOCK, c.BLOCK]), [key])
+    k_out = copy(s, "dve", plan.kT[:, :, c.PAST :], turned.unsqueeze(1).to_broadcast([128, c.BLOCK, c.BLOCK]), [flipped])
     return q_out, k_out, v_out
 def scores(s, plan, spread_marks):
     kit, marks = s.kit, []
~~~

The kernel should build and the run should end with a data race, a RaceCondition between the pe transpose into bank 4 and the dve copy into kT; likely no deadlock and no semaphore race.

~~~text
tile_stack_qformer_siglip_santa.py: 38 modules, 1725 lines
E   concourse.bass_interp.WorkerRaceCondition: Worker process crashed during simulation: 1 (exit code 1), 2 (exit code 1), 3 (exit code 1), 5 (exit code 1), 6 (exit code 1), 7 (exit code 1), 8 (exit code 1)
E   Worker 1 raised bass_rust.PsumBankConflict: PSUM bank conflict (core 0): DVE READ(bank4) and the earlier PE WRITE(bank4) both use PSUM bank 4, partitions 0-31, and nothing orders them: the earlier instruction is PE instruction #834 and engine DVE is only synchronized with PE instructions through #833. Two engines may not access one 2048-byte PSUM bank within the same 32-partition quadrant at the same time, reads included and whether or not their bytes overlap (here partitions 0-127 on PE and 0-127 on DVE): the bank is one single-ported RAM per partition and the hardware does not arbitrate. On trn2 the NEFF runs to completion and NRT reports TRAINIUM_NC_ERROR_TYPE_PSUM_COLLISION (NRT_EXEC_COMPLETED_WITH_ERR, code 1004), a colliding read can return corrupted data and a colliding Activation or DVE write is mostly dropped; measured for every pairing of a PE write, an Activation read or write and a DVE read or write in one block, clean across quadrants and across banks. Order the two with a semaphore wait, or put them on different banks. (neuron-cc's scheduler fences such pairs, in a 
E   Prior Instruction I-3487 :  PE Matmult wait:S[act]>=82 out=[dt.bfloat16@bank4_set:[[1024, 128], [1, 12]]] in=[dt.bfloat16@timed_kernel/eye_96_set:[[128, 12], [1, 12]], dt.bfloat16@timed_kernel/k_row_225_set:[[128, 12], [1, 128]]] start_tensor_calc=True stop_tensor_calc=True is_transpose=True tile_size=(32, 128) tile_position=(0, 0)  update:S[pe]++1 layer=timed_kernel
E   Current Instruction I-3491 : DVE TensorCopy wait:S[pe]>=183 out=[dt.bfloat16@timed_kernel/t_kT_221_set+320:[[3984, 128], [332, 12], [1, 12]]] in=[dt.bfloat16@bank4_set:[[1024, 128], [0, 12], [1, 12]]]  update:S[dve]++1 layer=timed_kernel
E   Prior WRITE AP: PhysicalAccessPattern(ap=[[1024, 128], [1, 12]], offset=0, dtype=dt.bfloat16, dynamic_ap_info=None, memref='bank4', memsetref='bank4_set', shape_register=None, bass_ap=None)
E   Current READ AP: PhysicalAccessPattern(ap=[[1024, 128], [0, 12], [1, 12]], offset=0, dtype=dt.bfloat16, dynamic_ap_info=None, memref='bank4', memsetref='bank4_set', shape_register=None, bass_ap=None)
E   Prior Instruction Traceback:
E     File "test_sim_stack_qformer_siglip_santa.py", line 1161, in test_tile_stack_qformer_siglip_santa
E       _rtest()
E     File "test_sim_stack_qformer_siglip_santa.py", line 867, in test_tile_stack_qformer_siglip_santa
E       _ret = tile_stack_qformer_siglip_santa_kernel(tc, ins, outs)
E     File "src/main.py:6, in tile_stack_qformer_siglip_santa_kernel
E       schedule__run(tc, ins, outs)
E     File "src/schedule.py:53, in schedule__run
E       gate = santa_layer__attend(kit, three, wires)
E     File "src/santa/layer.py:24, in santa_layer__attend
E       *ready, values = santa_attention__spread(s, plan)
E     File "src/santa/attention.py:27, in santa_attention__spread
E       key = common_matmul__flips(s, [(turned, plan.k_row[:, :])], [row])
E     File "src/common/matmul.py:17, in common_matmul__flips
E       ins = s.kit.pe.transpose(out, in_, eye[:rows, :rows])
E   Current Instruction Traceback:
E     File "test_sim_stack_qformer_siglip_santa.py", line 1161, in test_tile_stack_qformer_siglip_santa
E       _rtest()
E     File "test_sim_stack_qformer_siglip_santa.py", line 867, in test_tile_stack_qformer_siglip_santa
E       _ret = tile_stack_qformer_siglip_santa_kernel(tc, ins, outs)
E     File "src/main.py:6, in tile_stack_qformer_siglip_santa_kernel
E       schedule__run(tc, ins, outs)
E     File "src/schedule.py:53, in schedule__run
E       gate = santa_layer__attend(kit, three, wires)
E     File "src/santa/layer.py:24, in santa_layer__attend
E       *ready, values = santa_attention__spread(s, plan)
E     File "src/santa/attention.py:31, in santa_attention__spread
E       k_out = common_matmul__copy(s, "dve", plan.kT[:, :, santa_config__PAST :], turned.unsqueeze(1).to_broadcast([128, santa_config__BLOCK, santa_config__BLOCK]), [flipped])
E     File "src/common/matmul.py:45, in common_matmul__copy
E       return s.op(engine, after, s.engines[engine].tensor_copy, out, in_)
E     File "src/common/order.py:29, in op
E       return self.mark(engine, call(*args, **kwargs))
E   (The other workers' errors are in this exception's `raised`, and on stderr.)
1 failed
~~~

## Why

In src/santa/attention.py, pe transposes k_row into turned in bank 4 (line 27), and dve copies turned into plan.kT (line 31) after waiting for the mark key; with that wait the check passed. With key replaced by flipped, the mark of the sixteen earlier transposes, the run ended with a PsumBankConflict on bank 4: dve was synchronized with pe only through instruction #833, and the transpose was #834. That run isolates this one wait. No run isolates the moved w_cv and w_cq loads, to_half into mixT2, or the later y0 and y1 posts.

In these runs the copy of turned into kT held where it waited for the mark of the transpose that wrote turned, and failed where it waited for the mark of earlier transposes on the same engine.

Read before the verdict: src/common/stream.py:1-60, src/qformer/loads.py:1-60, src/schedule.py:1-70, src/qformer/source.py:1-50, src/qformer/layer.py:1-80, src/common/order.py:1-80, src/qformer/plan.py:1-80, src/common/exchange.py:1-80, src/santa/plan.py:1-60, src/qformer/close.py:1-60.
